# Will this change to a Trainium2 kernel pass its check?

The kernel runs 3 model parts in a row (pe, gru, lumina) on the 8 cores of one Trainium2 chip. It is written with Tile and Bass and kept as a source tree under src/, which a build step joins into one file. The check builds it, runs it in the instruction-level simulator with the race detector on, and compares the outputs with a reference. The source before the change passes.

## The change

~~~diff
--- a/src/common/rope.py
+++ b/src/common/rope.py
@@ -1,23 +1,23 @@
 from src.common.names import ALU, P
-def tables(k, jobs, wide, banks):
-    nc, sb = k.nc, k.sb
-    turned, copied = {}, {}
-    for g, (angles, out) in enumerate(jobs):
+class Tables:
+    def __init__(self, wide, banks):
+        self.wide, self.banks, self.turned, self.copied = wide, banks, {}, {}
+    def add(self, k, angles, out):
+        nc, sb, g = k.nc, k.sb, len(self.copied)
         n, slot = angles.shape[1], 4 * (g % 2)
-        k.pool.after(k.pe, turned.get(g - 2))
+        k.pool.after(k.pe, self.turned.get(g - 2))
         for h in range(2):
             src = angles.unsqueeze(3).broadcast_to([P, n, 32, 2])
-            spread = k.pool.mark(nc.gpsimd.tensor_copy(wide[:, slot : slot + n, h], src))
-        ps = sb.bank_bf(banks[g % 2])
+            spread = k.pool.mark(nc.gpsimd.tensor_copy(self.wide[:, slot : slot + n, h], src))
+        ps = sb.bank_bf(self.banks[g % 2])
         k.pe.after(k.pool, spread)
-        k.pe.after(k.act, copied.get(g - 2))
+        k.pe.after(k.act, self.copied.get(g - 2))
         for t in range(n):
-            src = wide[:, slot + t].rearrange("p h i two -> p (h i two)")
+            src = self.wide[:, slot + t].rearrange("p h i two -> p (h i two)")
             inst = nc.tensor.transpose(ps[:, t * P : (t + 1) * P], src, sb.k_ident[:, :])
-        turned[g] = k.pe.mark(inst)
-        k.act.after(k.pe, turned[g])
-        copied[g] = k.act.mark(nc.scalar.copy(out, ps[:, 0 : n * P].rearrange("p (t c b) -> p t c b", c=8, b=16)))
-    return copied[len(jobs) - 1]
+        self.turned[g] = k.pe.mark(inst)
+        k.act.after(k.pe, self.turned[g])
+        self.copied[g] = k.act.mark(nc.scalar.copy(out, ps[:, 0 : n * P].rearrange("p (t c b) -> p t c b", c=8, b=16)))
 class Turn:
     cos = sin = done = turned = None
 def rotate(k, raw, raw_mark, n, cos, sin, bank, bank_free, t1, t2, before, outs, adder):
--- /dev/null
+++ b/src/common/warm.py
@@ -0,0 +1,5 @@
+def warm(k, bank, count):
+    rhs = k.sb.k_mats[:, :, :].rearrange("p a b -> p (a b)")
+    for _ in range(count):
+        k.nc.tensor.matmul(k.sb.bank(bank), lhsT=k.sb.k_ident[:, :], rhs=rhs, start=True, stop=True)
+
--- a/src/lumina/enter.py
+++ b/src/lumina/enter.py
@@ -43,8 +43,10 @@
     for line, mark in free:
         k.pe.after(line, mark)
     batch.done(k.pool)
-    jobs = [(sb.l_angn[:, i], out[:, :].rearrange("p (c s b) -> p s c b", s=2, b=16)) for i, out in enumerate((sb.l_cosT, sb.l_sinT))]
-    return rope.tables(k, jobs, sb.l_angx, BANKS_ANGLES)
+    tables = rope.Tables(sb.l_angx, BANKS_ANGLES)
+    for i, out in enumerate((sb.l_cosT, sb.l_sinT)):
+        tables.add(k, sb.l_angn[:, i], out[:, :].rearrange("p (c s b) -> p s c b", s=2, b=16))
+    return tables.copied[1]
 def blank(k):
     nc, sb = k.nc, k.sb
     nc.vector.memset(sb.l_qa[64:128, :, :], 0.0)
--- a/src/pe/first.py
+++ b/src/pe/first.py
@@ -2,6 +2,7 @@
 from src.pe import norm, project
 from src.pe.config import CHUNKS, TILES, columns
 LAST = {3: 0, 7: 1, 9: 2}
+IDLE = {1: 3, 2: 3, 3: 3, 6: 2, 7: 3, 9: 2}
 def blank(k):
     nc, sb = k.nc, k.sb
     k.pool.chain(nc.gpsimd.memset(sb.pe_va[:, :, 64:192], 1.0))
@@ -11,15 +12,14 @@
     sb = k.sb
     n, p = norm.Norm(), project.Chunks()
     loads.consts.done(k.pe)
-    loads.angles.done(k.pool)
     jobs = [(sb.pe_angn[:, i, c[0] : c[0] + c[1]], columns(out, c)) for c in CHUNKS for i, out in enumerate((sb.pe_cosT, sb.pe_sinT))]
-    tables = rope.tables(k, jobs, sb.pe_angx, (4, 5))
+    tables = rope.Tables(sb.pe_angx, (4, 5))
     norm.stats(k, n, 0, loads.x[0])
     norm.rows(k, n, 0)
     norm.stats(k, n, 1, loads.x[1])
     norm.rows(k, n, 1)
     norm.scale(k, n, 0)
-    norm.turn(k, n, 0, (0, 1))
+    norm.turn(k, n, 0, (0, 1), project.BANK_SPARE, 10)
     marks = {}
     for t in range(2, TILES + 4):
         if t < TILES:
@@ -27,12 +27,17 @@
             norm.rows(k, n, t)
         if t - 1 < TILES:
             norm.scale(k, n, t - 1)
-            norm.turn(k, n, t - 1, (0, 1))
+            norm.turn(k, n, t - 1, (0, 1), project.BANK_SPARE, IDLE.get(t - 1, 0))
         if t == 3:
             scaled, bias = project.fold(k, loads.qkv, loads.early)
+            loads.angles.done(k.pool)
+        if 3 <= t < 6:
+            tables.add(k, *jobs[2 * t - 6])
+            tables.add(k, *jobs[2 * t - 5])
         i = LAST.get(t - 3)
         if i is not None:
-            project.turn(k, p, i, CHUNKS[i], tables, k.dve if i == 2 else k.pool)
+            k.pe.after(k.act, tables.copied[5])
+            project.turn(k, p, i, CHUNKS[i], tables.copied[5], k.dve if i == 2 else k.pool)
             project.values(k, p, i, CHUNKS[i], marks[i][2], bias)
         i = LAST.get(t - 1)
         if i is not None:
--- a/src/pe/layer.py
+++ b/src/pe/layer.py
@@ -12,24 +12,24 @@
         self.x = [Batch(tc, f"x{t}") for t in range(TILES)]
 def start(k):
     loads = Loads(k)
+    load.x_tiles(k, loads.x)
+    consts.load(k, loads.consts)
+    load.projection_weights(k, loads.qkv)
+    vectors.load_early(k, loads.early)
     load.angles(k, loads.angles)
-    consts.load(k, loads.consts)
-    load.x_tiles(k, loads.x)
-    vectors.load_early(k, loads.early)
-    load.projection_weights(k, loads.qkv)
     vectors.load_late(k, loads.late)
     return loads
 def run(k):
     nc, sb = k.nc, k.sb
     loads = start(k)
     loads.x[TILES - 1].done(k.sp)
-    for key, out, in_ in (*load.output_weights(k), *load.up_weights(k), *load.down_weights(k)[:5]):
+    for key, out, in_ in (*load.output_weights(k), *load.up_weights(k), *load.down_weights(k)[:4]):
         k.stream.push(key, out, in_)
     projected = first.run(k, loads)
     for which in range(2):
         k.sp.after(projected.turns[2, which].adder, projected.turns[2, which].done)
     load.own_rows(k, loads.own)
-    for key, out, in_ in load.down_weights(k)[5:]:
+    for key, out, in_ in load.down_weights(k)[4:]:
         k.stream.push(key, out, in_, [(k.dve, k.norms.rows[TILES - 1])])
     s = attention.run(k, projected)
     cols = vectors.turn(k, loads.late, 0, s.max_ring.read[s.max_ring.count - 2])
--- a/src/pe/load.py
+++ b/src/pe/load.py
@@ -6,7 +6,7 @@
         batches[t].load(k.nc.sync, k.sb.pe_x[:, t], k.ins["pe_x"][t * 128 : (t + 1) * 128, :])
 def angles(k, batch):
     for i, name in enumerate(("pe_cos", "pe_sin")):
-        batch.load(k.nc.gpsimd, k.sb.pe_angn[:, i], k.ins[name][:, :].rearrange("(t p) d -> p t d", p=128))
+        batch.load(k.nc.scalar, k.sb.pe_angn[:, i], k.ins[name][:, :].rearrange("(t p) d -> p t d", p=128))
 def own_rows(k, batch):
     nc, sb = k.nc, k.sb
     x = k.ins["pe_x"][:, :].rearrange("(i c b) d -> c i b d", c=8, b=16)
--- a/src/pe/norm.py
+++ b/src/pe/norm.py
@@ -1,4 +1,5 @@
 from src.common import consts
+from src.common.warm import warm
 from src.common.names import ALU, P
 from src.pe.config import CHUNKS, EPS, KC
 class Norm:
@@ -22,17 +23,18 @@
     nc, sb, slot = k.nc, k.sb, t % 3
     k.dve.after(k.pool, s.roots[t])
     k.dve.after(k.dve, s.stats[t])
-    k.dve.after(k.pe, s.turned.get(t - 2))
+    k.dve.after(k.pe, s.turned.get(t - 4))
     s.rows[t] = k.dve.mark(
-        nc.vector.tensor_scalar(out=sb.pe_hn[:, t % 2], in0=sb.pe_x[:, t], scalar1=sb.v_mv[:, slot, 0:1], scalar2=sb.v_rs[:, slot : slot + 1], op0=ALU.subtract, op1=ALU.mult)
+        nc.vector.tensor_scalar(out=sb.pe_hn[:, t % 4], in0=sb.pe_x[:, t], scalar1=sb.v_mv[:, slot, 0:1], scalar2=sb.v_rs[:, slot : slot + 1], op0=ALU.subtract, op1=ALU.mult)
     )
-def turn(k, s, t, banks):
+def turn(k, s, t, banks, spare, idle):
     nc, sb, bank = k.nc, k.sb, banks[t % 2]
     ps = sb.bank_bf(bank).rearrange("p (k t) -> p k t", k=KC)
+    warm(k, spare, idle)
     k.pe.after(k.dve, s.rows[t])
     k.pe.after(k.act, s.copied.get(t - 2))
     for c in range(KC):
-        inst = nc.tensor.transpose(ps[:, c], sb.pe_hn[:, t % 2, c:1024:KC], sb.k_ident[:, :])
+        inst = nc.tensor.transpose(ps[:, c], sb.pe_hn[:, t % 4, c:1024:KC], sb.k_ident[:, :])
     s.turned[t] = k.pe.mark(inst)
     first, blocks, at, n, _, _ = CHUNKS[min(t // 4, 2)]
     dst = sb.pe_hT[:, :, at : at + n].rearrange("p k (c i b) -> p k i c b", c=8, i=blocks)[:, :, t - first]
--- a/src/pe/plan.py
+++ b/src/pe/plan.py
@@ -1,7 +1,7 @@
 from src.common.names import BF, F32, P
 W_QKV, W_O, W_UP, W_DN, A0 = 4096, 10240, 26624, 92160, 157696
 X_TILES = W_DN + 45056
-DN_HEAD = 20
+DN_HEAD = 16
 ROWS = (
     ("w_qkv", W_QKV, (P, 3, 8, P), BF, "start", "qkv"),
     ("w_o", W_O, (P, 8, 1024), BF, "start", "wo"),
@@ -10,7 +10,7 @@
     ("w_dn_tail", W_DN + DN_HEAD * 2048, (P, 32 - DN_HEAD, 1024), BF, "att", "down"),
     ("pe_x", X_TILES, (P, 10, 1024), BF, "start", "qkv"),
     ("pe_hT", A0, (P, 8, 1280), BF, "start", "qkv"),
-    ("pe_hn", A0 + 20480, (P, 2, 1024), BF, "start", "qkv"),
+    ("pe_hn", W_DN + 32768, (P, 4, 1024), BF, "start", "qkv"),
     ("pe_qb", A0 + 24576, (P, 2, 512), BF, "start", "qkv"),
     ("pe_t1", A0 + 26624, (P, 2, 512), BF, "start", "qkv"),
     ("pe_t2", W_DN + 40960, (P, 2, 512), BF, "start", "qkv"),
--- a/src/pe/project.py
+++ b/src/pe/project.py
@@ -1,7 +1,7 @@
 from src.common import rope
 from src.common.names import ACT, ALU, P
 from src.pe.config import CHUNKS, KC
-BANK_Q, BANK_K, BANKS_TURN, BANKS_V = 2, 3, (4, 5), (6, 7)
+BANK_Q, BANK_K, BANKS_TURN, BANK_V, BANK_SPARE = 2, 3, (4, 5), 6, 7
 def fold(k, weights, early):
     nc, sb = k.nc, k.sb
     weights.done(k.pe)
@@ -41,8 +41,8 @@
         for c in range(KC):
             inst = nc.tensor.matmul(ps, lhsT=sb.w_qkv[:, which, c], rhs=sb.pe_hT[:, c, t0 : t0 + n], start=(c == 0), stop=(c == KC - 1))
         marks.append(k.pe.mark(inst))
-    ps = sb.bank(BANKS_V[i % 2])[:, 0:n]
-    k.pe.after(k.dve, s.values.get(i - 2))
+    ps = sb.bank(BANK_V)[:, 0:n]
+    k.pe.after(k.dve, s.values.get(i - 1))
     for t in range(n // P):
         for c in range(KC):
             at = t0 + t * P
@@ -74,7 +74,7 @@
 def values(k, s, i, chunk, mark, bias):
     nc, sb = k.nc, k.sb
     _, _, t0, n, _, _ = chunk
-    ps = sb.bank(BANKS_V[i % 2])[:, 0:n].rearrange("p (t f) -> p t f", f=P)
+    ps = sb.bank(BANK_V)[:, 0:n].rearrange("p (t f) -> p t f", f=P)
     a, tiles = t0 // P, n // P
     k.dve.after(k.pe, mark)
     k.dve.after(k.act, bias)
~~~

## Review

The diff moves pe_hn to W_DN + 32768 with four slots, drops DN_HEAD to 16, and interleaves rope tables with the PE layer. What lies at those bytes and in which phase, per src/pe/plan.py?

~~~text
$ cat -n src/pe/plan.py | sed -n '1,80p'
1	from src.common.names import BF, F32, P
2	W_QKV, W_O, W_UP, W_DN, A0 = 4096, 10240, 26624, 92160, 157696
3	X_TILES = W_DN + 45056
4	DN_HEAD = 20
5	ROWS = (
6	    ("w_qkv", W_QKV, (P, 3, 8, P), BF, "start", "qkv"),
7	    ("w_o", W_O, (P, 8, 1024), BF, "start", "wo"),
8	    ("w_up", W_UP, (P, 8, 8, 512), BF, "start", "up"),
9	    ("w_dn", W_DN, (P, DN_HEAD, 1024), BF, "start", "down"),
10	    ("w_dn_tail", W_DN + DN_HEAD * 2048, (P, 32 - DN_HEAD, 1024), BF, "att", "down"),
11	    ("pe_x", X_TILES, (P, 10, 1024), BF, "start", "qkv"),
12	    ("pe_hT", A0, (P, 8, 1280), BF, "start", "qkv"),
13	    ("pe_hn", A0 + 20480, (P, 2, 1024), BF, "start", "qkv"),
14	    ("pe_qb", A0 + 24576, (P, 2, 512), BF, "start", "qkv"),
15	    ("pe_t1", A0 + 26624, (P, 2, 512), BF, "start", "qkv"),
16	    ("pe_t2", W_DN + 40960, (P, 2, 512), BF, "start", "qkv"),
17	    ("pe_cvb", A0 + 28672, (P, P), F32, "start", "qkv"),
18	    ("pe_qa", A0 + 29184, (P, 2, 1280), BF, "start", "att"),
19	    ("pe_ka", A0 + 34304, (P, 2, 1280), BF, "start", "att"),
20	    ("pe_va", A0 + 39424, (P, 10, 256), BF, "start", "att"),
21	    ("pe_cosT", A0 + 44544, (P, 1280), BF, "start", "qkv"),
22	    ("pe_sinT", A0 + 47104, (P, 1280), BF, "start", "qkv"),
23	    ("pe_mixall", A0 + 49664, (P, 8, 160), BF, "start", "wo"),
24	    ("v_bqkv", A0 + 53504, (1, 3, P), BF, "start", "qkv"),
25	    ("pe_angn", A0 + 52224, (P, 2, 10, 32), BF, "start", "qkv"),
26	    ("pe_angx", W_DN + 43008, (P, 8, 2, 32, 2), BF, "start", "qkv"),
27	    ("pe_PT0", A0, (P, 10, 512), BF, "att", "att"),
28	    ("pe_PT1", A0 + 10240, (P, 10, 512), BF, "att", "att"),
29	    ("pe_m2", A0 + 20480, (P, 2, 8, 2), F32, "att", "att"),
30	    ("pe_m1", A0 + 20608, (P, 2, 8), F32, "att", "att"),
31	    ("pe_ln", A0 + 20672, (P, 512), F32, "att", "att"),
32	    ("pe_rl", A0 + 22720, (P, 512), F32, "att", "att"),
33	    ("pe_mix", A0 + 24768, (P, 8, 160), BF, "att", "wo"),
34	    ("pe_xo", A0 + 44544, (P, 2, 1024), BF, "att", "att"),
35	    ("pe_xT", A0 + 52224, (P, 8, 160), BF, "att", "wo"),
36	    ("pe_x2", A0, (P, 8, 160), F32, "wo", "down"),
37	    ("pe_x2b", A0 + 5120, (P, 8, 160), BF, "wo", "wo"),
38	    ("pe_c", A0 + 7680, (P, 8, 160), F32, "wo", "wo"),
39	    ("pe_sq", A0 + 12800, (P, 8, 160), BF, "wo", "wo"),
40	    ("pe_h2", A0 + 15360, (P, 8, 160), BF, "wo", "up"),
41	    ("pe_rstd", A0 + 17920, (P, 2, 160), F32, "wo", "wo"),
42	    ("pe_hid", A0 + 29184, (P, 32, 160), BF, "up", "down"),
43	    ("pe_y0", A0 + 19200, (P, 8, 160), BF, "down", "gru_out"),
44	    ("pe_y0n", A0 + 21760, (P, 2, 1024), BF, "down", "gru"),
45	)
~~~

plan.py: pe_hn would cover W_DN+32768 to W_DN+40960, ending where pe_t2 starts at line 16; the shrunken w_dn ends at 32768 and w_dn_tail starts there in phase att. How does src/pe/load.py split the down weights between the two tensors and which queue does each load use?

~~~text
$ cat -n src/pe/load.py | sed -n '1,80p'
1	from concourse import bass
2	from src.pe.config import TILES
3	from src.pe.plan import DN_HEAD
4	def x_tiles(k, batches):
5	    for t in range(TILES):
6	        batches[t].load(k.nc.sync, k.sb.pe_x[:, t], k.ins["pe_x"][t * 128 : (t + 1) * 128, :])
7	def angles(k, batch):
8	    for i, name in enumerate(("pe_cos", "pe_sin")):
9	        batch.load(k.nc.gpsimd, k.sb.pe_angn[:, i], k.ins[name][:, :].rearrange("(t p) d -> p t d", p=128))
10	def own_rows(k, batch):
11	    nc, sb = k.nc, k.sb
12	    x = k.ins["pe_x"][:, :].rearrange("(i c b) d -> c i b d", c=8, b=16)
13	    mine = x[bass.ds(k.pid, 1)]
14	    batch.load(nc.sync, sb.pe_xo[:, 0], mine[0:1, 0:8].squeeze(0))
15	    batch.load(nc.sync, sb.pe_xo[0:32, 1], mine[0:1, 8:10].squeeze(0))
16	def projection_weights(k, batch):
17	    for i, name in enumerate(("pe_w_q", "pe_w_k", "pe_w_v")):
18	        batch.load(k.nc.scalar, k.sb.w_qkv[:, i], k.ins[name][:, :].rearrange("(p k) n -> p k n", k=8))
19	def output_weights(k):
20	    src = k.ins["pe_w_o"][:, :].rearrange("(k p) n -> p k n", p=128)
21	    return [(f"w_o{i}", k.sb.w_o[:, 4 * i : 4 * i + 4], src[:, 4 * i : 4 * i + 4]) for i in range(2)]
22	def up_weights(k):
23	    src = k.ins["pe_w_up"][:, :].rearrange("(k p) (g n) -> p g k n", p=128, n=512)
24	    return [(f"w_up{g}", k.sb.w_up[:, g], src[:, g]) for g in range(8)]
25	def down_weights(k):
26	    src = k.ins["pe_w_down"][:, :].rearrange("(j p) n -> p j n", p=128)
27	    head = DN_HEAD // 4
28	    out = [(f"w_dn{g}", k.sb.w_dn[:, 4 * g : 4 * g + 4], src[:, 4 * g : 4 * g + 4]) for g in range(head)]
29	    for g in range(head, 8):
30	        at = 4 * g - DN_HEAD
31	        out.append((f"w_dn{g}", k.sb.w_dn_tail[:, at : at + 4], src[:, 4 * g : 4 * g + 4]))
32	    return out
~~~

load.py derives the split from DN_HEAD, so group 4 becomes the tail's first four tiles, exactly the bytes of the new pe_hn. The start order also changes. In which order does src/pe/layer.py issue the loads, and what guards the pushes of the last down weights?

~~~text
$ cat -n src/pe/layer.py | sed -n '1,70p'
1	from src.common import consts, tables, vectors
2	from src.common.lines import Batch
3	from src.gru import layer as gru_layer
4	from src.lumina import layer as lumina_layer
5	from src.pe import attention, first, load, mlp, output
6	from src.pe.config import TILES
7	class Loads:
8	    def __init__(self, k):
9	        tc = k.tc
10	        self.early, self.late, self.consts, self.qkv = (Batch(tc, n) for n in ("early", "late", "consts", "qkv"))
11	        self.angles, self.own = Batch(tc, "angles"), Batch(tc, "own")
12	        self.x = [Batch(tc, f"x{t}") for t in range(TILES)]
13	def start(k):
14	    loads = Loads(k)
15	    load.angles(k, loads.angles)
16	    consts.load(k, loads.consts)
17	    load.x_tiles(k, loads.x)
18	    vectors.load_early(k, loads.early)
19	    load.projection_weights(k, loads.qkv)
20	    vectors.load_late(k, loads.late)
21	    return loads
22	def run(k):
23	    nc, sb = k.nc, k.sb
24	    loads = start(k)
25	    loads.x[TILES - 1].done(k.sp)
26	    for key, out, in_ in (*load.output_weights(k), *load.up_weights(k), *load.down_weights(k)[:5]):
27	        k.stream.push(key, out, in_)
28	    projected = first.run(k, loads)
29	    for which in range(2):
30	        k.sp.after(projected.turns[2, which].adder, projected.turns[2, which].done)
31	    load.own_rows(k, loads.own)
32	    for key, out, in_ in load.down_weights(k)[5:]:
33	        k.stream.push(key, out, in_, [(k.dve, k.norms.rows[TILES - 1])])
34	    s = attention.run(k, projected)
35	    cols = vectors.turn(k, loads.late, 0, s.max_ring.read[s.max_ring.count - 2])
36	    x_mark = output.own_transposed(k, loads.own, (2, 3), (s.max_ring.read[s.max_ring.count - 1],) * 2)
37	    h2 = output.run(k, x_mark, s)
38	    tables.use(k, tables.GELU)
39	    act, x2_mark = mlp.up(k, h2)
40	    tables.use(k, tables.GATES)
41	    for line in (k.act, k.dve):
42	        k.x.departed(line, k.x.sent)
43	    gru_layer.prefetch(k)
44	    lumina_layer.prefetch_early(k)
45	    entry = gru_layer.Entry(k, gru_layer.small_loads(k, [(k.pe, k.wo_done)]))
46	    return mlp.down(k, act, x2_mark, entry.chunk), entry
~~~

Hazards named: group 4 against PE reads of pe_hn; bank 7 warm writes; banks 4 and 5 shared by the rope tables and the turn of the projections; the single V bank; batch counts. What banks and waits does src/pe/project.py have?

~~~text
$ cat -n src/pe/project.py | sed -n '1,80p'
1	from src.common import rope
2	from src.common.names import ACT, ALU, P
3	from src.pe.config import CHUNKS, KC
4	BANK_Q, BANK_K, BANKS_TURN, BANKS_V = 2, 3, (4, 5), (6, 7)
5	def fold(k, weights, early):
6	    nc, sb = k.nc, k.sb
7	    weights.done(k.pe)
8	    early.done(k.pe)
9	    ps, pv = sb.bank(BANK_Q), sb.bank(BANK_K)[:, 0:P]
10	    for i in range(2):
11	        for c in range(KC):
12	            nc.tensor.matmul(ps[:, i : i + 1], lhsT=sb.w_qkv[:, i, c], rhs=sb.v_ba[:, c : c + 1], start=(c == 0), stop=False)
13	        inst = nc.tensor.matmul(ps[:, i : i + 1], lhsT=sb.v_bqkv[:, i], rhs=sb.k_ones[0:1, 0:1], start=False, stop=True)
14	    qk = k.pe.mark(inst)
15	    for c in range(KC):
16	        nc.tensor.matmul(pv, lhsT=sb.v_ba[:, c : c + 1].broadcast_to([P, P]), rhs=sb.w_qkv[:, 2, c], start=(c == 0), stop=False)
17	    v = k.pe.mark(nc.tensor.matmul(pv, lhsT=sb.k_ones[0:1, :], rhs=sb.v_bqkv[:, 2], start=False, stop=True))
18	    early.done(k.dve)
19	    gains = k.dve.mark(nc.vector.tensor_copy(sb.v_gaf[:, :], sb.v_ga[:, :]))
20	    k.dve.after(k.pe, qk)
21	    nc.vector.tensor_copy(sb.v_cqk[:, :], ps[:, 0:2])
22	    k.act.after(k.pe, v)
23	    bias = k.act.mark(nc.scalar.copy(sb.pe_cvb[:, :], pv))
24	    k.dve.after(k.pe, v)
25	    k.dve.after(k.dve, gains)
26	    for c in range(KC):
27	        inst = nc.vector.tensor_scalar_mul(sb.w_qkv[:, :, c], sb.w_qkv[:, :, c], sb.v_gaf[:, c : c + 1])
28	    return k.dve.mark(inst), bias
29	class Chunks:
30	    def __init__(self):
31	        self.raw, self.turns, self.values = {}, {}, {}
32	def products(k, s, i, chunk, ready):
33	    nc, sb = k.nc, k.sb
34	    _, _, t0, n, _, _ = chunk
35	    for line, mark in ready:
36	        k.pe.after(line, mark)
37	    marks = []
38	    for which, bank in enumerate((BANK_Q, BANK_K)):
39	        ps = sb.bank(bank)[:, 0:n]
40	        k.pe.after(k.act, s.raw.get((i - 1, which)))
41	        for c in range(KC):
42	            inst = nc.tensor.matmul(ps, lhsT=sb.w_qkv[:, which, c], rhs=sb.pe_hT[:, c, t0 : t0 + n], start=(c == 0), stop=(c == KC - 1))
43	        marks.append(k.pe.mark(inst))
44	    ps = sb.bank(BANKS_V[i % 2])[:, 0:n]
45	    k.pe.after(k.dve, s.values.get(i - 2))
46	    for t in range(n // P):
47	        for c in range(KC):
48	            at = t0 + t * P
49	            inst = nc.tensor.matmul(ps[:, t * P : (t + 1) * P], lhsT=sb.pe_hT[:, c, at : at + P], rhs=sb.w_qkv[:, 2, c], start=(c == 0), stop=(c == KC - 1))
50	    marks.append(k.pe.mark(inst))
51	    return marks
52	def raw(k, s, i, n, marks):
53	    for which, bank in enumerate((BANK_Q, BANK_K)):
54	        k.act.after(k.pe, marks[which])
55	        before = s.turns.get((i - 1, which))
56	        if before:
57	            k.act.after(k.pool, before.cos)
58	        s.raw[i, which] = k.act.mark(
59	            k.nc.scalar.activation(out=k.sb.pe_qb[:, which, 0:n], in_=k.sb.bank(bank)[:, 0:n], func=ACT.Identity, bias=k.sb.v_cqk[:, which : which + 1], scale=1.0)
60	        )
61	def turn(k, s, i, chunk, tables, adder):
62	    sb = k.sb
63	    _, _, t0, n, _, _ = chunk
64	    cols = slice(t0, t0 + n)
65	    k.pool.after(k.act, tables)
66	    k.dve.after(k.act, tables)
67	    for which, dst in enumerate((sb.pe_qa, sb.pe_ka)):
68	        outs = [(slice(0, 64), dst[0:64, 0, cols]), (slice(64, 128), dst[0:64, 1, cols])]
69	        before = s.turns.get((i - 1, which))
70	        s.turns[i, which] = rope.rotate(
71	            k, sb.pe_qb[:, which, 0:n], (k.act, s.raw[i, which]), n, sb.pe_cosT[:, cols], sb.pe_sinT[:, cols], BANKS_TURN[which],
72	            (k.dve, before.sin if before else None), sb.pe_t1[:, which, 0:n], sb.pe_t2[:, which, 0:n], before, outs, adder,
73	        )
74	def values(k, s, i, chunk, mark, bias):
75	    nc, sb = k.nc, k.sb
76	    _, _, t0, n, _, _ = chunk
77	    ps = sb.bank(BANKS_V[i % 2])[:, 0:n].rearrange("p (t f) -> p t f", f=P)
78	    a, tiles = t0 // P, n // P
79	    k.dve.after(k.pe, mark)
80	    k.dve.after(k.act, bias)
~~~

What order does src/pe/first.py give to folding, rotations and chunk projections?

~~~text
$ cat -n src/pe/first.py | sed -n '1,60p'
1	from src.common import rope
2	from src.pe import norm, project
3	from src.pe.config import CHUNKS, TILES, columns
4	LAST = {3: 0, 7: 1, 9: 2}
5	def blank(k):
6	    nc, sb = k.nc, k.sb
7	    k.pool.chain(nc.gpsimd.memset(sb.pe_va[:, :, 64:192], 1.0))
8	    k.pool.chain(nc.gpsimd.memset(sb.pe_qa[64:128, :, :], 0.0))
9	    return k.pool.chain(nc.gpsimd.memset(sb.pe_ka[64:128, :, :], 1.0))
10	def run(k, loads):
11	    sb = k.sb
12	    n, p = norm.Norm(), project.Chunks()
13	    loads.consts.done(k.pe)
14	    loads.angles.done(k.pool)
15	    jobs = [(sb.pe_angn[:, i, c[0] : c[0] + c[1]], columns(out, c)) for c in CHUNKS for i, out in enumerate((sb.pe_cosT, sb.pe_sinT))]
16	    tables = rope.tables(k, jobs, sb.pe_angx, (4, 5))
17	    norm.stats(k, n, 0, loads.x[0])
18	    norm.rows(k, n, 0)
19	    norm.stats(k, n, 1, loads.x[1])
20	    norm.rows(k, n, 1)
21	    norm.scale(k, n, 0)
22	    norm.turn(k, n, 0, (0, 1))
23	    marks = {}
24	    for t in range(2, TILES + 4):
25	        if t < TILES:
26	            norm.stats(k, n, t, loads.x[t])
27	            norm.rows(k, n, t)
28	        if t - 1 < TILES:
29	            norm.scale(k, n, t - 1)
30	            norm.turn(k, n, t - 1, (0, 1))
31	        if t == 3:
32	            scaled, bias = project.fold(k, loads.qkv, loads.early)
33	        i = LAST.get(t - 3)
34	        if i is not None:
35	            project.turn(k, p, i, CHUNKS[i], tables, k.dve if i == 2 else k.pool)
36	            project.values(k, p, i, CHUNKS[i], marks[i][2], bias)
37	        i = LAST.get(t - 1)
38	        if i is not None:
39	            marks[i] = project.products(k, p, i, CHUNKS[i], [(k.act, n.copied[t - 1]), (k.dve, scaled)])
40	            project.raw(k, p, i, CHUNKS[i][3], marks[i])
41	    k.norms, p.blank = n, blank(k)
42	    return p
~~~

Which waits and buffers does src/pe/norm.py use for statistics, rows, scaling and the turn?

~~~text
$ cat -n src/pe/norm.py | sed -n '1,70p'
1	from src.common import consts
2	from src.common.names import ALU, P
3	from src.pe.config import CHUNKS, EPS, KC
4	class Norm:
5	    def __init__(self):
6	        self.stats, self.roots, self.rows, self.turned, self.copied = {}, {}, {}, {}, {}
7	def stats(k, s, t, x_batch):
8	    nc, sb, slot = k.nc, k.sb, t % 3
9	    x = sb.pe_x[:, t]
10	    x_batch.done(k.dve)
11	    nc.vector.bn_stats(sb.v_st[:, slot, 0], x[:, 0:512])
12	    m = k.dve.mark(nc.vector.bn_stats(sb.v_st[:, slot, 1], x[:, 512:1024]))
13	    k.dve.after(k.dve, m)
14	    s.stats[t] = k.dve.mark(nc.vector.bn_aggr(sb.v_mv[:, slot], sb.v_st[:, slot].rearrange("p a b -> p (a b)")))
15	def rows(k, s, t):
16	    nc, sb, slot = k.nc, k.sb, t % 3
17	    rs = sb.v_rs[:, slot : slot + 1]
18	    k.pool.after(k.dve, s.stats[t])
19	    k.pool.chain(nc.gpsimd.tensor_scalar_add(rs, sb.v_mv[:, slot, 1:2], EPS))
20	    s.roots[t] = k.pool.mark(consts.inverse_root(k, rs, 1))
21	def scale(k, s, t):
22	    nc, sb, slot = k.nc, k.sb, t % 3
23	    k.dve.after(k.pool, s.roots[t])
24	    k.dve.after(k.dve, s.stats[t])
25	    k.dve.after(k.pe, s.turned.get(t - 2))
26	    s.rows[t] = k.dve.mark(
27	        nc.vector.tensor_scalar(out=sb.pe_hn[:, t % 2], in0=sb.pe_x[:, t], scalar1=sb.v_mv[:, slot, 0:1], scalar2=sb.v_rs[:, slot : slot + 1], op0=ALU.subtract, op1=ALU.mult)
28	    )
29	def turn(k, s, t, banks):
30	    nc, sb, bank = k.nc, k.sb, banks[t % 2]
31	    ps = sb.bank_bf(bank).rearrange("p (k t) -> p k t", k=KC)
32	    k.pe.after(k.dve, s.rows[t])
33	    k.pe.after(k.act, s.copied.get(t - 2))
34	    for c in range(KC):
35	        inst = nc.tensor.transpose(ps[:, c], sb.pe_hn[:, t % 2, c:1024:KC], sb.k_ident[:, :])
36	    s.turned[t] = k.pe.mark(inst)
37	    first, blocks, at, n, _, _ = CHUNKS[min(t // 4, 2)]
38	    dst = sb.pe_hT[:, :, at : at + n].rearrange("p k (c i b) -> p k i c b", c=8, i=blocks)[:, :, t - first]
39	    k.act.after(k.pe, s.turned[t])
40	    s.copied[t] = k.act.mark(nc.scalar.copy(dst, ps.rearrange("p k (c b) -> p k c b", b=16)))
~~~

first.py shows products 1 at t=8 after values 0 at t=6, and products 2 at t=10 after values 1 in the same iteration. How does src/common/rope.py guard wide, banks and the rotation?

~~~text
$ cat -n src/common/rope.py | sed -n '1,60p'
1	from src.common.names import ALU, P
2	def tables(k, jobs, wide, banks):
3	    nc, sb = k.nc, k.sb
4	    turned, copied = {}, {}
5	    for g, (angles, out) in enumerate(jobs):
6	        n, slot = angles.shape[1], 4 * (g % 2)
7	        k.pool.after(k.pe, turned.get(g - 2))
8	        for h in range(2):
9	            src = angles.unsqueeze(3).broadcast_to([P, n, 32, 2])
10	            spread = k.pool.mark(nc.gpsimd.tensor_copy(wide[:, slot : slot + n, h], src))
11	        ps = sb.bank_bf(banks[g % 2])
12	        k.pe.after(k.pool, spread)
13	        k.pe.after(k.act, copied.get(g - 2))
14	        for t in range(n):
15	            src = wide[:, slot + t].rearrange("p h i two -> p (h i two)")
16	            inst = nc.tensor.transpose(ps[:, t * P : (t + 1) * P], src, sb.k_ident[:, :])
17	        turned[g] = k.pe.mark(inst)
18	        k.act.after(k.pe, turned[g])
19	        copied[g] = k.act.mark(nc.scalar.copy(out, ps[:, 0 : n * P].rearrange("p (t c b) -> p t c b", c=8, b=16)))
20	    return copied[len(jobs) - 1]
21	class Turn:
22	    cos = sin = done = turned = None
23	def rotate(k, raw, raw_mark, n, cos, sin, bank, bank_free, t1, t2, before, outs, adder):
24	    nc, sb, r = k.nc, k.sb, Turn()
25	    r.adder = adder
26	    ps = sb.bank(bank)[:, 0:n]
27	    for line in (k.pe, k.pool):
28	        line.after(*raw_mark)
29	    k.pe.after(*bank_free)
30	    r.turned = k.pe.mark(nc.tensor.matmul(ps, lhsT=sb.k_turn[:, :], rhs=raw, start=True, stop=True))
31	    if before:
32	        k.pool.after(before.adder, before.done)
33	        k.dve.after(before.adder, before.done)
34	    r.cos = k.pool.mark(nc.gpsimd.tensor_mul(t1, raw, cos))
35	    k.dve.after(k.pe, r.turned)
36	    r.sin = k.dve.mark(nc.vector.tensor_mul(t2, ps, sin))
37	    adder.after(k.pool, r.cos)
38	    adder.after(k.dve, r.sin)
39	    for rows, dst in outs:
40	        inst = adder.e.tensor_tensor(out=dst, in0=t1[rows], in1=t2[rows], op=ALU.add)
41	        r.done = k.pool.chain(inst) if adder is k.pool else k.dve.mark(inst)
42	    return r
~~~

rope.py shows banks 4 and 5 released by copied[5], which the new first.py waits for on PE before the first rotation. The warm matmul reads k_mats and k_ident, whose shapes and writers are not yet seen. What does src/common/consts.py load or write, and does the pool root read any loaded value whose wait moved?

~~~text
$ cat -n src/common/consts.py | sed -n '1,60p'
1	import numpy as np
2	import ml_dtypes
3	from src.common.names import ALU, BF, F32, P
4	ROWS = (
5	    ("k_mats", 0, (P, 4, P), BF, "start", "end"),
6	    ("k_minus", 1024, (P, P), F32, "start", "end"),
7	    ("k_neghalf", 3200, (P, 1), F32, "start", "end"),
8	    ("k_eps", 3232, (P, 4), F32, "start", "end"),
9	)
10	EPS_COLS = (1e-5, 1e-6, 0.0, 1.0)
11	def tables():
12	    ident, turn, head = np.eye(P), np.zeros((P, P)), np.zeros((P, P))
13	    for i in range(0, P, 2):
14	        turn[i + 1, i], turn[i, i + 1] = -1.0, 1.0
15	    head[:64, :64] = head[64:, 64:] = 1.0 / 64
16	    return np.concatenate([ident, turn, head, np.ones((P, P))], axis=1).astype(ml_dtypes.bfloat16)
17	def name_matrices(sb):
18	    sb.k_ident, sb.k_turn, sb.k_head, sb.k_ones = (sb.k_mats[:, i] for i in range(4))
19	def load(k, batch):
20	    nc, sb = k.nc, k.sb
21	    packed = nc.inline_tensor(tables(), name="const_tables")
22	    minus = nc.inline_tensor((-np.eye(P)).astype(np.float32), name="const_minus")
23	    batch.load(nc.scalar, sb.k_mats[:, :, :].rearrange("p a b -> p (a b)"), packed[:, :])
24	    batch.load(nc.scalar, sb.k_minus[:, :], minus[:, :])
25	    nc.gpsimd.memset(sb.k_neghalf[:, :], -0.5)
26	    for i, eps in enumerate(EPS_COLS):
27	        inst = nc.gpsimd.memset(sb.k_eps[:, i : i + 1], eps)
28	    k.pool.chain(inst)
29	def inverse_root(k, x, n, rows=P):
30	    return k.nc.gpsimd.tensor_tensor(out=x, in0=x, in1=k.sb.k_neghalf[0:rows, :].broadcast_to([rows, n]), op=ALU.pow)
~~~

consts.py puts constants on the scalar queue; besides its input x, the root reads only k_neghalf, which a memset writes. Shapes: k_mats is BF 4 by P, so 512 columns. The push order decides the pe_hn overwrite. Where in src/ are the stream class, sp line, memory phases and bank helpers defined?

~~~text
$ grep -rnE 'class |def (push|wait|bank|bank_bf|place|release|alloc)|stream|Line\(' src
src/main.py:6:from src.common.stream import Stream
src/main.py:11:class Kern:
src/main.py:16:        self.pe, self.act, self.dve = Line(tc, nc.tensor, "pe"), Line(tc, nc.scalar, "act"), Line(tc, nc.vector, "dve")
src/main.py:17:        self.pool, self.sp = Line(tc, nc.gpsimd, "pool"), Line(tc, nc.sync, "sp")
src/main.py:18:        self.stream, self.x = Stream(tc, self.sp), Exchange(tc, nc)
src/pe/norm.py:4:class Norm:
src/pe/output.py:29:        k.stream.wait(k.pe, f"w_o{i}")
src/pe/layer.py:7:class Loads:
src/pe/layer.py:27:        k.stream.push(key, out, in_)
src/pe/layer.py:33:        k.stream.push(key, out, in_, [(k.dve, k.norms.rows[TILES - 1])])
src/pe/mlp.py:15:            k.stream.wait(k.pe, f"w_up{j // 4}")
src/pe/mlp.py:37:                    k.stream.wait(k.pe, f"w_dn{j // 4}")
src/pe/project.py:29:class Chunks:
src/pe/attention.py:6:class State:
src/gru/output.py:11:        k.stream.wait(k.pe, f"g_w_o{i}")
src/gru/layer.py:9:            k.stream.push(key, out, in_, [(k.pe, mark)])
src/gru/layer.py:16:class Entry:
src/gru/steps.py:6:class Steps:
src/gru/steps.py:76:        k.stream.wait(k.pe, f"g_w_in{i}")
src/gru/steps.py:82:        k.stream.wait(k.pe, f"g_w_back{i}")
src/common/arena.py:16:class Arena:
src/common/arena.py:31:    def bank(self, first, count=1):
src/common/arena.py:33:    def bank_bf(self, first, count=1):
src/common/lines.py:1:class Line:
src/common/lines.py:19:class Batch:
src/common/stream.py:2:class Stream:
src/common/stream.py:5:        self.sems = [tc.alloc_semaphore(f"stream_{i}") for i in range(LANES)]
src/common/stream.py:8:    def push(self, key, out, in_, free=()):
src/common/stream.py:17:    def wait(self, line, key):
src/common/stream.py:20:        name = f"stream_{lane}"
src/common/results.py:2:class Rows:
src/common/rope.py:21:class Turn:
src/common/exchange.py:1:class Exchange:
src/common/softmax.py:2:class Pass:
src/build.py:43:class Module:
src/build.py:112:            self.edit(n.lineno, line.index(n.name.encode(), line.index(b"class " if isinstance(n, ast.ClassDef) else b"def ", n.col_offset) + 4), n.name, self.prefix + n.name)
src/build.py:181:    def place(name):
src/lumina/output.py:12:        k.stream.wait(k.pe, f"l_w_o{i}")
src/lumina/layer.py:5:        k.stream.push(key, out, in_, [(k.pe, k.up_done[7])])
src/lumina/layer.py:8:        k.stream.push(key, out, in_, [(k.pe, k.down_done)])
(46 lines in all)
~~~

How does src/common/arena.py place tiles and phases, and is overlap policed?

~~~text
$ cat -n src/common/arena.py | sed -n '1,60p'
1	from src.common.names import BF, F32, P
2	FIRST, END = 16512, 229344
3	BANK = 512
4	STAGES = ("start", "qkv", "att", "wo", "up", "down", "gru", "gru_out", "l_in", "l_qkv", "l_att", "l_wo", "l_ff", "l_down", "end")
5	WIDTH = {BF: 2, F32: 4}
6	def row_bytes(shape, dtype):
7	    n = WIDTH[dtype]
8	    for d in shape[1:]:
9	        n *= d
10	    return n
11	def clash(a, b):
12	    (_, at_a, shape_a, type_a, from_a, to_a), (_, at_b, shape_b, type_b, from_b, to_b) = a, b
13	    bytes_meet = at_a < at_b + row_bytes(shape_b, type_b) and at_b < at_a + row_bytes(shape_a, type_a)
14	    stage = STAGES.index
15	    return bytes_meet and stage(from_a) <= stage(to_b) and stage(from_b) <= stage(to_a)
16	class Arena:
17	    def __init__(self, nc, rows):
18	        self.rows = list(rows)
19	        for i, a in enumerate(self.rows):
20	            assert a[1] % 32 == 0 and FIRST + a[1] + row_bytes(a[2], a[3]) <= END, a
21	            for b in self.rows[:i]:
22	                assert not clash(a, b), (a, b)
23	        self._whole = {}
24	        for name, at, shape, dtype, _, _ in self.rows:
25	            self._whole[name] = nc.alloc_sbuf_tensor_at(name, list(shape), dtype, offset=FIRST + at)
26	            setattr(self, name, self._whole[name])
27	        self._psum = nc.alloc_psum_tensor("psum_banks", [P, 8 * BANK], F32)
28	    def whole(self, names):
29	        shapes = {name: shape for name, _, shape, _, _, _ in self.rows}
30	        return [*(self._whole[n][tuple(slice(None) for _ in shapes[n])] for n in names), self._psum[:, :]]
31	    def bank(self, first, count=1):
32	        return self._psum[:, first * BANK : (first + count) * BANK]
33	    def bank_bf(self, first, count=1):
34	        return self.bank(first, count).bitcast(BF)
~~~

The arena asserts no overlap of bytes between rows whose phases meet. The overwrite of pe_hn depends on the push. Which lane, count and free waits does src/common/stream.py use?

~~~text
$ cat -n src/common/stream.py | sed -n '1,40p'
1	LANES = 6
2	class Stream:
3	    def __init__(self, tc, sp):
4	        self.sp = sp
5	        self.sems = [tc.alloc_semaphore(f"stream_{i}") for i in range(LANES)]
6	        self.count = 0
7	        self.at = {}
8	    def push(self, key, out, in_, free=()):
9	        i, lane = self.count, self.count % LANES
10	        if i >= LANES:
11	            self.sp.e.wait_ge(self.sems[lane], 16 * (i // LANES))
12	        for line, mark in free:
13	            self.sp.after(line, mark)
14	        self.sp.e.dma_start(out=out, in_=in_).then_inc(self.sems[lane], 16)
15	        self.at[key] = i
16	        self.count += 1
17	    def wait(self, line, key):
18	        i = self.at[key]
19	        lane, value = i % LANES, 16 * (i // LANES + 1)
20	        name = f"stream_{lane}"
21	        if line.seen.get(name, 0) < value:
22	            line.e.wait_ge(self.sems[lane], value)
23	            line.seen[name] = value
~~~

Closed so far: stream indices are unchanged, since only the slice boundary moves, and group 4 waits on turns[2], which follow raw, PE products and copied[9]. Banks after the projections remain open. How does src/pe/attention.py first use banks, in particular 6 and 7, after the warm writes, and what does it wait for?

~~~text
$ cat -n src/pe/attention.py | sed -n '1,80p'
1	from src.common import softmax, tables
2	from src.common.names import AXIS, P
3	from src.pe.config import CHUNKS, SCALE, TILES
4	PIECES = ((0, 640), (640, 640))
5	BANKS_MAX, BANKS_SCORE, BANKS_OUT = (0, 2), (4, 5), (6, 7)
6	class State:
7	    def __init__(self):
8	        self.max_ring, self.score_ring = softmax.Pass(BANKS_MAX), softmax.Pass(BANKS_SCORE)
9	        self.rows, self.max_done, self.weighed, self.divided = {}, {}, {}, {}
10	def max_units(k, s, j):
11	    sb, nc = k.sb, k.nc
12	    _, _, t0, n, _, _ = CHUNKS[j]
13	    tiles = n // P
14	    def unit(h, t, i):
15	        q = sb.pe_qa[:, h, t0 + t * P : t0 + (t + 1) * P]
16	        k0, width = PIECES[i]
17	        softmax.max_unit(k, s.max_ring, q, sb.pe_ka[:, h], k0, width, sb.pe_m2[:, j % 2, h * 4 + t, i : i + 1])
18	    def finish():
19	        k.dve.after(*s.max_ring.read[s.max_ring.count - 1])
20	        for h in range(2):
21	            m = sb.pe_m1[:, j % 2, 4 * h : 4 * h + tiles]
22	            mark = k.dve.mark(nc.vector.reduce_max(out=m, in_=sb.pe_m2[:, j % 2, 4 * h : 4 * h + tiles], axis=AXIS.X))
23	            s.rows[j, h] = softmax.max_rows(k, m, mark, tiles, s.max_ring, sb.pe_qa[64:65, h, t0 : t0 + n])
24	    units = [lambda h=h, t=t, i=i: unit(h, t, i) for h in range(2) for t in range(tiles) for i in range(2)]
25	    return units + [finish]
26	def weigh(k, s, j, beside):
27	    sb, nc = k.sb, k.nc
28	    _, _, t0, n, each, own = CHUNKS[j]
29	    probs = (sb.pe_PT0, sb.pe_PT1)
30	    units = [(t, h) for t in range(TILES) for h in range(2)]
31	    scored, beside = {}, list(beside)
32	    for i in range(len(units) + 2):
33	        if i < len(units):
34	            t, h = units[i]
35	            k.pe.after(k.act, s.rows[j, h])
36	            free = (k.pe, s.weighed.get((j - 1, t, h)))
37	            scored[i] = softmax.score_unit(k, s.score_ring, sb.pe_qa[:, h, t0 : t0 + n], sb.pe_ka[:, h, t * P : (t + 1) * P], n, SCALE, probs[h][:, t, 0:n], free)
38	        if beside:
39	            beside.pop(0)()
40	        if i >= 2:
41	            t, h = units[i - 2]
42	            if t == 0:
43	                k.pe.after(k.dve, s.divided.get((j - 1, h)))
44	            s.weighed[j, t, h] = softmax.value_unit(k, sb.bank(BANKS_OUT[h])[:, 0:n], sb.pe_va[:, t, h * P : h * P + P], probs[h][:, t, 0:n], scored[i - 2], t == 0, t == TILES - 1)
45	    for rest in beside:
46	        rest()
47	    last = TILES - 1
48	    outs = [(BANKS_OUT[h], s.weighed[j, last, h], h == 1) for h in range(2)]
49	    inverse = softmax.inverse_sums(k, outs, n, sb.pe_ln, sb.pe_rl, (k.dve, s.divided.get((j - 1, 1))))
50	    k.dve.after(k.act, inverse)
51	    for h in range(2):
52	        mine = slice(64 * h, 64 * h + 64)
53	        k.dve.after(k.pe, s.weighed[j, last, h])
54	        src = sb.bank(BANKS_OUT[h])[mine, 0:n].rearrange("p (c w) -> p c w", w=each)
55	        rec = sb.pe_rl[mine, 0:n].rearrange("p (c w) -> p c w", w=each)
56	        s.divided[j, h] = k.dve.mark(nc.vector.tensor_mul(sb.pe_mix[mine, :, own : own + each], src, rec))
57	    k.pool.after(k.dve, s.divided[j, 1])
58	    k.x.scatter(f"mix{j}", sb.pe_mixall[:, :, own : own + each], sb.pe_mix[:, :, own : own + each])
59	def run(k, p):
60	    s = State()
61	    last = len(CHUNKS) - 1
62	    for i in range(len(CHUNKS)):
63	        for which in range(2):
64	            k.pe.after(p.turns[i, which].adder, p.turns[i, which].done)
65	    k.pe.after(k.dve, p.values[last])
66	    k.pe.after(k.pool, p.blank)
67	    tables.use(k, tables.ATTENTION)
68	    for unit in max_units(k, s, 0):
69	        unit()
70	    for j in range(len(CHUNKS)):
71	        weigh(k, s, j, max_units(k, s, j + 1) if j + 1 < len(CHUNKS) else ())
72	    return s
~~~

Bank 7 next belongs to attention's output sums (BANKS_OUT), written by PE. Rows of other layers before stage wo were not printed; arena.py line 22 would refuse a clash.

## Verdict

1. Memory: pe_hn takes 4*1024*2=8192 bytes from W_DN+32768, ending at pe_t2 (W_DN+40960). w_dn ends at 16*2048=32768; w_dn_tail starts in att.
2. Overwrite risk, the weightiest: group 4 now covers pe_hn. Its push follows sp.after on turns[2] (layer.py 30). Those follow raw[2], products 2 and copied[9], hence the last transposes. Push order and lane counts stay.
3. pe_hn: four slots and turned(t-4) match.
4. Bank 6: values(i-1) precedes products(i): values 0 at t=6 before products 1 at t=8; values 1 precedes products 2 within t=10. products waits for it on PE.
5. Banks 4, 5: tables 0 to 5 are emitted at t=3 to 5; copied[5] on PE precedes the rotations at t=6. Pool's wait for turned[g-2] guards wide, PE's wait for copied[g-2] guards the banks. Pool and DVE also wait for copied[5].
6. Bank 7: warm is PE work after consts.done; its output is unread. k_mats gives 512 columns. Attention next writes it from PE.
7. Queue: angles move to scalar, one batch, awaited by pool at t=3.
8. Waits name earlier marks, so no cycle was found.
9. Open: rows of other layers before wo and a DMA queue limit, both weighed as small.

Forecast: passes.

## The check

~~~text
tile_stack_pe_gru_lumina.py: 44 modules, 1645 lines
Relative error of output 0 in the simulator: 2.944e-03
Relative error of output 1 in the simulator: 3.911e-03
Relative error of output 2 in the simulator: 4.379e-03
1 passed
~~~

## What the pass rests on

The verdict run printed 1 passed, with relative errors 2.944e-03, 3.911e-03 and 4.379e-03. The choice is the wait on values(i-1) for bank 6: rows[9] is emitted before values 1, so no read line orders them otherwise. Does products 2 collide with the read of values 1 once that wait looks two chunks back?

In src/pe/project.py, the PE wait on values.get(i - 1) keeps products(i) from writing bank 6 while the DVE still reads the previous chunk's V sums there. With i - 2 the wait for values 0 before products 1 is likely replaced by rows[7], emitted later on the DVE, but at t=10 values 1 is emitted after rows[9], so products 2 would write bank 6 with nothing ordering it after that read. The race detector should report the pair on PE and DVE.

~~~diff
--- a/src/pe/project.py
+++ b/src/pe/project.py
@@ -42,7 +42,7 @@
             inst = nc.tensor.matmul(ps, lhsT=sb.w_qkv[:, which, c], rhs=sb.pe_hT[:, c, t0 : t0 + n], start=(c == 0), stop=(c == KC - 1))
         marks.append(k.pe.mark(inst))
     ps = sb.bank(BANK_V)[:, 0:n]
-    k.pe.after(k.dve, s.values.get(i - 1))
+    k.pe.after(k.dve, s.values.get(i - 2))
     for t in range(n // P):
         for c in range(KC):
             at = t0 + t * P
~~~

PSUM bank conflict: the race detector should report the PE matmuls of products 2 into PSUM bank 6 against the DVE tensor_tensor of values 1, which reads the same bank without an order.

~~~text
tile_stack_pe_gru_lumina.py: 44 modules, 1645 lines
E   concourse.bass_interp.WorkerRaceCondition: Worker process crashed during simulation: 1 (exit code 1), 2 (exit code 1), 3 (exit code 1), 4 (exit code 1), 5 (exit code 1), 6 (exit code 1), 7 (exit code 1), 8 (exit code 1)
E   Worker 1 raised bass_rust.PsumBankConflict: PSUM bank conflict (core 0): PE WRITE(psum_banks) and the earlier DVE READ(psum_banks) both use PSUM bank 6, partitions 0-31, and nothing orders them: the earlier instruction is DVE instruction #58 and engine PE is only synchronized with DVE instructions through #54. Two engines may not access one 2048-byte PSUM bank within the same 32-partition quadrant at the same time, reads included and whether or not their bytes overlap (here partitions 0-127 on DVE and 0-127 on PE): the bank is one single-ported RAM per partition and the hardware does not arbitrate. On trn2 the NEFF runs to completion and NRT reports TRAINIUM_NC_ERROR_TYPE_PSUM_COLLISION (NRT_EXEC_COMPLETED_WITH_ERR, code 1004), a colliding read can return corrupted data and a colliding Activation or DVE write is mostly dropped; measured for every pairing of a PE write, an Activation read or write and a DVE read or write in one block, clean across quadrants and across banks. Order the two with a semaphore wait, or put them on different banks. (neuron-cc's scheduler fences such pai
E   Prior Instruction I-802 : DVE TensorTensor out=[dt.bfloat16@timed_kernel/pe_va_130_set+1216:[[2560, 128], [256, 4], [1, 64]]] in=[dt.float32@psum_banks_set+3136:[[4096, 128], [128, 4], [1, 64]], dt.float32@timed_kernel/pe_cvb_127_set+64:[[128, 128], [0, 4], [1, 64]]] op=AluOpType.add  update:S[line_dve]++1 layer=timed_kernel
E   Current Instruction I-820 :  PE Matmult out=[dt.float32@psum_banks_set+3072:[[4096, 128], [1, 128]]] in=[dt.bfloat16@timed_kernel/w_qkv_116_set+2048:[[3072, 128], [1, 128]], dt.bfloat16@timed_kernel/pe_hT_122_set+1024:[[10240, 128], [1, 128]]] start_tensor_calc=True stop_tensor_calc=False tile_size=(128, 128) tile_position=(0, 0)  layer=timed_kernel
E   Prior READ AP: PhysicalAccessPattern(ap=[[4096, 128], [128, 4], [1, 64]], offset=3136, dtype=dt.float32, dynamic_ap_info=None, memref='psum_banks', memsetref='psum_banks_set', shape_register=None, bass_ap=None)
E   Current WRITE AP: PhysicalAccessPattern(ap=[[4096, 128], [1, 128]], offset=3072, dtype=dt.float32, dynamic_ap_info=None, memref='psum_banks', memsetref='psum_banks_set', shape_register=None, bass_ap=None)
E   Prior Instruction Traceback:
E     File "test_sim_stack_pe_gru_lumina.py", line 1161, in test_tile_stack_pe_gru_lumina
E       _rtest()
E     File "test_sim_stack_pe_gru_lumina.py", line 867, in test_tile_stack_pe_gru_lumina
E       _ret = tile_stack_pe_gru_lumina_kernel(tc, ins, outs)
E     File "src/main.py:35, in tile_stack_pe_gru_lumina_kernel
E       schedule__run(k)
E     File "src/schedule.py:12, in schedule__run
E       y, entry = pe_layer__run(k)
E     File "src/pe/layer.py:28, in pe_layer__run
E       projected = pe_first__run(k, loads)
E     File "src/pe/first.py:41, in pe_first__run
E       pe_project__values(k, p, i, pe_config__CHUNKS[i], marks[i][2], bias)
E     File "src/pe/project.py:83, in pe_project__values
E       inst = nc.vector.tensor_tensor(out=sb.pe_va[:, a : a + tiles, at : at + 64], in0=ps[:, :, 64 * h : 64 * h + 64], in1=add, op=common_names__ALU.add)
E   Current Instruction Traceback:
E     File "test_sim_stack_pe_gru_lumina.py", line 1161, in test_tile_stack_pe_gru_lumina
E       _rtest()
E     File "test_sim_stack_pe_gru_lumina.py", line 867, in test_tile_stack_pe_gru_lumina
E       _ret = tile_stack_pe_gru_lumina_kernel(tc, ins, outs)
E     File "src/main.py:35, in tile_stack_pe_gru_lumina_kernel
E       schedule__run(k)
E     File "src/schedule.py:12, in schedule__run
E       y, entry = pe_layer__run(k)
E     File "src/pe/layer.py:28, in pe_layer__run
E       projected = pe_first__run(k, loads)
E     File "src/pe/first.py:44, in pe_first__run
E       marks[i] = pe_project__products(k, p, i, pe_config__CHUNKS[i], [(k.act, n.copied[t - 1]), (k.dve, scaled)])
E     File "src/pe/project.py:49, in pe_project__products
E       inst = nc.tensor.matmul(ps[:, t * common_names__P : (t + 1) * common_names__P], lhsT=sb.pe_hT[:, c, at : at + common_names__P], rhs=sb.w_qkv[:, 2, c], start=(c == 0), stop=(c == pe_config__KC - 1))
E   (The other workers' errors are in this exception's `raised`, and on stderr.)
1 failed
~~~

## Why

In src/pe/project.py the change puts the V sums of every chunk in PSUM bank 6, and products(i) makes PE wait on line_dve for values(i - 1). In src/pe/first.py values 1 is emitted before products 2, so its mark exists when that wait is written. The changed kernel passed. With i - 2 instead, the run ended in PsumBankConflict on bank 6: PE was synchronized with the DVE only through #54, while the read was #58. That isolates this wait; no run isolates the four-slot pe_hn, the rope tables or the angle loads. In the source before and in the version that passed, products made PE wait for the values step that last read a V bank before rewriting it, two chunks back with two banks and one back with one; two back with one bank failed.

Read before the verdict: src/pe/plan.py:1-80, src/pe/load.py:1-80, src/pe/layer.py:1-70, src/pe/project.py:1-80, src/pe/first.py:1-60, src/pe/norm.py:1-70, src/common/rope.py:1-60, src/common/consts.py:1-60, src/common/arena.py:1-60, src/common/stream.py:1-40, src/pe/attention.py:1-80.
